# Will this change to a Trainium2 kernel pass its check?

The kernel runs 3 model parts in a row (internlm, longf, tinymoe) on the 8 cores of one Trainium2 chip. It is written with Tile and Bass and kept as a source tree under src/, which a build step joins into one file. The check builds it, runs it in the instruction-level simulator with the race detector on, and compares the outputs with a reference. The source before the change passes.

## The change

~~~diff
--- a/src/common/exchange.py
+++ b/src/common/exchange.py
@@ -9,18 +9,13 @@
         self.used += 1
         got = self.handle.remote_dma_broadcast_einops(out, src, remote_sem=sem, **pattern)
         self.handle.wait_inc(sem, got, acquire=[out])
-    def to_first(self, whole, landing, src):
+    def to_first(self, wholes, pairs):
         sem = self.handle.sems[self.used]
         self.used += 1
-        self.sent.append((sem, first.send(self.tc, self.handle, sem, landing, src), whole))
+        self.sent.append((sem, first.send(self.tc, self.handle, sem, pairs), wholes))
+        return self.sent[-1]
     def collect(self, store):
         first.collect(self.tc, self.handle, self.sent, store)
-    def gather_from(self, senders, out, src, pattern, landing):
-        sems = self.handle.sems[self.used : self.used + 2]
-        self.used += 2
-        got, gained = first.gather_from(self.tc, self.handle, senders, sems, out, src, pattern, landing)
-        self.handle.wait_inc(sems[0], got, acquire=[out[:, :senders]])
-        return sems[1], gained, out[:, senders:]
     def gather(self, out, src, pattern, **sizes):
         self._send(out, src, repeat=pattern, sizes=sizes)
     def scatter(self, out, src, pattern, **sizes):
--- a/src/common/first.py
+++ b/src/common/first.py
@@ -7,30 +7,25 @@
 def route(arm):
     phys = int(logical_to_physical_core_id(arm.logical - arm.logical % CORES, arm.node_id_4))
     return PhysicalAddress.from_phys(phys, node_id=arm.node_id_4), get_dma_mask_from_physical(arm.pa.phys, phys)
-def send(tc, handle, sem, landing, src):
-    gains = {}
+def send(tc, handle, sem, pairs):
+    gains = 0
     for rank, arm in arms(tc, ENGINE.Pool):
         if rank == 0:
-            handle.wait_entry_barrier(synchronizes=[landing(0)])
+            handle.wait_entry_barrier(synchronizes=[landing(0) for landing, _ in pairs])
             continue
         first, mask = route(arm)
-        handle.remote_dma(landing(rank), src, remote_sem=sem, pid=first.pnc, routing_id=first.rid, dma_engine_mask=mask)
-        gains[rank] = mask.bit_count()
-    return sum(gains.values())
-def gather_from(tc, handle, senders, sems, out, src, pattern, landing):
-    gains, got = 0, 0
-    for rank, arm in arms(tc, ENGINE.Pool):
-        if rank < senders:
-            got = handle.remote_dma_broadcast_einops(out, src, remote_sem=sems[0], repeat=pattern)
-        else:
-            first, mask = route(arm)
-            handle.remote_dma(landing(rank), src, remote_sem=sems[1], pid=first.pnc, routing_id=first.rid, dma_engine_mask=mask)
-            gains += mask.bit_count() if arm.logical < CORES else 0
-    return got * senders // CORES, gains
+        for landing, src in pairs:
+            handle.remote_dma(landing(rank), src, remote_sem=sem, pid=first.pnc, routing_id=first.rid, dma_engine_mask=mask)
+        gains += mask.bit_count() * len(pairs) if arm.logical < CORES else 0
+    return gains
+def on_first(tc, store):
+    for rank, _ in arms(tc, ENGINE.SP):
+        if rank == 0:
+            store()
 def collect(tc, handle, received, store):
     for rank, _ in arms(tc, ENGINE.Pool, ENGINE.SP, ENGINE.Activation):
         if rank == 0:
-            for sem, gain, landing in received:
-                handle.wait_inc(sem, gain, acquire=[landing])
+            for sem, gain, landings in received:
+                handle.wait_inc(sem, gain, acquire=landings)
             store()
 
--- a/src/common/program.py
+++ b/src/common/program.py
@@ -16,7 +16,7 @@
         self.turns = Banks(self.arena, [5, 4])
         self.mixes = Banks(self.arena, [5])
         self.heads = Banks(self.arena, [6, 7])
-        self.outputs = Banks(self.arena, [7])
+        self.outputs = Banks(self.arena, [7, 6])
         self.near = Banks(self.arena, [2, 3], width=2)
         self.scores = Banks(self.arena, [4, 5])
         self.sums = Banks(self.arena, [6, 7])
--- a/src/common/softmax.py
+++ b/src/common/softmax.py
@@ -1,13 +1,17 @@
 from src.common.types import ALU, FN, FREE
-def softmax(nc, weights, scores, scale, small):
-    low, bias, total, inverse = (small[:, n, :] for n in range(4))
+def exponents(nc, weights, scores, scale, small):
+    low, bias, total = (small[:, n, :] for n in range(3))
     for n, score in enumerate(scores):
         nc.vector.reduce_max(low[:, n : n + 1], score, axis=FREE, negate=True)
     nc.vector.tensor_single_scalar(bias, low, scale, ALU.mult)
     for n, score in enumerate(scores):
         one = slice(n, n + 1)
         nc.scalar.activation(weights[n], score, FN.Exp, bias=bias[:, one], scale=scale, accum_out=total[:, one])
-    nc.vector.reciprocal(inverse, total)
-    for n in range(len(scores)):
-        nc.vector.tensor_scalar_mul(weights[n], weights[n], inverse[:, n : n + 1])
+def normalize(nc, weights, small):
+    nc.vector.reciprocal(small[:, 3, :], small[:, 2, :])
+    for n, tile in enumerate(weights):
+        nc.vector.tensor_scalar_mul(tile, tile, small[:, 3, n : n + 1])
+def softmax(nc, weights, scores, scale, small):
+    exponents(nc, weights, scores, scale, small)
+    normalize(nc, weights, small)
 
--- a/src/internlm/attention.py
+++ b/src/internlm/attention.py
@@ -1,6 +1,6 @@
 from src.common.evac import copy
 from src.common.pe import chain, flip
-from src.common.softmax import softmax
+from src.common.softmax import exponents, normalize
 from src.common.types import BF16, F32, P
 from src.internlm.config import HEAD, QUERIES, SCALE, TILES
 BANK_TILES = 4
@@ -13,16 +13,22 @@
         k.nc.tensor.matmul(out[:, first:last, :], lhsT=query, rhs=keys[:, first:last, :], start=True, stop=last <= i)
     chain(k.nc, out[:, i, :], [(k.consts.ident[:], k.consts.upto[:])], start=False)
     return out
-def weigh(k, plan, i):
+def begin_weights(k, plan, i):
     scores = [score(k, plan, i, g)[:].rearrange("t j r -> t (j r)") for g in range(QUERIES)]
     tiles = plan.weighted[i] = [plan.weights.take() for _ in range(QUERIES)]
     flat = [t[:].rearrange("t j r -> t (j r)")[:, : (i + 1) * P] for t in tiles]
-    softmax(k.nc, flat, scores, SCALE, plan.small.take()[:])
+    plan.scored[i] = flat, plan.small.take()[:]
+    exponents(k.nc, flat, scores, SCALE, plan.scored[i][1])
+def end_weights(k, plan, i):
+    normalize(k.nc, *plan.scored[i])
+def weigh(k, plan, i):
+    begin_weights(k, plan, i)
+    end_weights(k, plan, i)
 def flip_weights(k, plan, i):
-    count, last = i + 1, i == TILES - 1
-    turned, turns = plan.weightsT.take(), k.pairs if last else k.turns
-    for g, engine in enumerate(("act" if last else "dve", "act")):
-        bank = turns.take("turn", [P, count, P], BF16)
+    count = i + 1
+    turned = plan.weightsT.take()
+    for g, engine in enumerate(("dve", "act")):
+        bank = k.turns.take("turn", [P, count, P], BF16)
         flip(k.nc, bank, [plan.weighted[i][g][:, j, :] for j in range(count)], k.consts.ident)
         copy(k.nc, engine, turned[:, :count, g, :], bank[:])
     plan.weighted[i] = turned
--- a/src/internlm/config.py
+++ b/src/internlm/config.py
@@ -11,6 +11,7 @@
 WEIGHTS = (("w_q", QUERIES * HEAD), ("w_k", HEAD), ("w_v", HEAD))
 CHUNKS = 2
 ANGLE_PARTS = (range(1), range(1, TILES))
-COLUMNS = 256
-READERS = 3
+READ = 768
+NEAR_COLUMNS = READ // 8
+FAR_COLUMNS = (WIDTH - READ) // 8
 
--- a/src/internlm/loads.py
+++ b/src/internlm/loads.py
@@ -1,6 +1,7 @@
 from src.common.stream import Load
 from src.common.types import P
 from src.internlm.config import ANGLE_PARTS, CHUNKS, QUERIES, STEPS, TILES, WEIGHTS
+from src.internlm.tokens import far_columns, near_columns
 def projection_loads(k, plan, c):
     size = STEPS // CHUNKS
     for (name, _), tile in zip(WEIGHTS, plan.w[c]):
@@ -21,7 +22,8 @@
     yield x[2]
     yield from angle_loads(k, plan, 1)
     yield from x[3:]
-def output_loads(k, plan):
-    src = k.ins["internlm_w_o"][:, :].rearrange("(r g p) n -> p r g n", g=QUERIES, p=P)
-    yield Load(plan.w_o, plan.w_o[:], src, "gpsimd")
+def output_loads(k, plan, core):
+    for tile, columns in ((plan.w_near, near_columns(core)), (plan.w_far, far_columns(core))):
+        src = k.ins["internlm_w_o"][:, columns].rearrange("(r g p) n -> p r g n", g=QUERIES, p=P)
+        yield Load(tile, tile[:], src, "gpsimd")
 
--- a/src/internlm/output.py
+++ b/src/internlm/output.py
@@ -1,19 +1,34 @@
-from src.common.first import collect
+from src.common.evac import copy
+from src.common.first import collect, on_first
 from src.common.pe import chain
-from src.common.types import ALU, CORES, F32, P
-from src.internlm.config import COLUMNS, QUERIES, READERS
-def project_out(k, link, plan, i):
-    out = k.outputs.take("proj", [P, COLUMNS], F32)
-    heads = [(r, g) for r in range(CORES) for g in range(QUERIES)]
-    chain(k.nc, out[:], [(plan.mix_all[i][:, r, g, :], plan.w_o[:, r, g, :]) for r, g in heads])
-    y = plan.y.take()
-    k.nc.vector.tensor_tensor(y[:], out[:], plan.x_own[:, i, :], ALU.add)
-    landing = lambda rank: plan.y_all[i][:, rank, :]
-    plan.landed[i] = link.gather_from(READERS, plan.y_all[i][:], y[:], "R t c -> S t R c", landing)
-def store_output(k, link, plan, tiles):
+from src.common.types import CORES, F32, P
+from src.internlm.config import QUERIES, READ
+def project_columns(k, plan, i, w, x):
+    out = k.outputs.take("proj", [P, x.shape[-1]], F32)
+    heads = [(plan.mix_all[i][:, r, g, :], w[:, r, g, :]) for r in range(CORES) for g in range(QUERIES)]
+    chain(k.nc, out[:], [(k.consts.ident[:], x), *heads])
+    return out
+def project_near(k, link, plan, i):
+    out, y = project_columns(k, plan, i, plan.w_near, plan.x_near[:, i, :]), plan.y.take()
+    copy(k.nc, "dve", y[:], out[:])
+    link.gather(plan.y_near[i][:], y[:], "R t c -> S t R c")
+def project_far(k, plan, i):
+    out = project_columns(k, plan, i, plan.w_far, plan.x_far[:, i, :])
+    copy(k.nc, "act", plan.y_far[i][:, 0, :], out[:])
+def send_far(link, plan, tiles):
+    def pair(i):
+        return lambda rank: plan.y_far[i][:, rank, :], plan.y_far[i][:, 0, :]
+    plan.landed[tiles] = link.to_first([plan.y_far[i][:, 1:, :] for i in tiles], [pair(i) for i in tiles])
+def store_near(k, plan, tiles):
     def store():
         for i in tiles:
-            rows = k.outs[0][i * P : (i + 1) * P, :]
-            k.nc.sync.dma_start(out=rows, in_=plan.y_all[i][:].rearrange("t r c -> t (r c)"))
-    collect(k.tc, link.handle, [plan.landed[i] for i in tiles], store)
+            rows = k.outs[0][i * P : (i + 1) * P, 0:READ]
+            k.nc.sync.dma_start(out=rows, in_=plan.y_near[i][:].rearrange("t r c -> t (r c)"))
+    on_first(k.tc, store)
+def store_far(k, link, plan, tiles):
+    def store():
+        for i in tiles:
+            rows = k.outs[0][i * P : (i + 1) * P, READ:]
+            k.nc.sync.dma_start(out=rows, in_=plan.y_far[i][:].rearrange("t r c -> t (r c)"))
+    collect(k.tc, link.handle, [plan.landed[tiles]], store)
 
--- a/src/internlm/plan.py
+++ b/src/internlm/plan.py
@@ -1,7 +1,7 @@
 from src.common.arena import A, B, C, D, Ring
 from src.common.memory import GATHERED, WORK, WORK_END, X_OWN, Y_ALL
 from src.common.types import BF16, CORES, F32, P
-from src.internlm.config import ANGLE_PARTS, CHUNKS, COLUMNS, HEAD, QUERIES, STEPS, TILES, TURNED, WEIGHTS, WIDTH
+from src.internlm.config import ANGLE_PARTS, CHUNKS, FAR_COLUMNS, HEAD, NEAR_COLUMNS, QUERIES, STEPS, TILES, TURNED, WEIGHTS, WIDTH
 ORDER = (1, 2, 3, 4, 0)
 class Plan:
     def __init__(self, k):
@@ -16,10 +16,16 @@
                 at += size * width * 2
         self.xT = Ring(a, "xT", [P, STEPS, P], BF16, D, 2, "attn1")
         self.mix_all = [a.sbuf("mix_all", [P, CORES, QUERIES, P], BF16, GATHERED + 4096 * i, "load-proj1") for i in tiles]
-        self.w_o = a.sbuf("w_o", [P, CORES, QUERIES, COLUMNS], BF16, D + 28_672, "load-proj1")
-        self.y = Ring(a, "y", [P, COLUMNS], BF16, B + 24_576, 3, "proj1-attn2")
-        self.x_own = a.sbuf("x_own", [P, TILES, COLUMNS], BF16, X_OWN, "load-proj1")
-        self.y_all = [a.sbuf("y_all", [P, CORES, COLUMNS], BF16, Y_ALL + 4096 * ORDER.index(i), "load-attn2") for i in tiles]
+        s = k.area(D + 28_672, D + 36_864)
+        self.w_near = s.take("w_near", [P, CORES, QUERIES, NEAR_COLUMNS], BF16, "load-proj1")
+        self.w_far = s.take("w_far", [P, CORES, QUERIES, FAR_COLUMNS], BF16, "load-proj1")
+        self.y = Ring(a, "y", [P, NEAR_COLUMNS], BF16, B + 24_576, 3, "proj1-attn2")
+        s = k.area(X_OWN, Y_ALL)
+        self.x_near = s.take("x_near", [P, TILES, NEAR_COLUMNS], BF16, "load-proj1")
+        self.x_far = s.take("x_far", [P, TILES, FAR_COLUMNS], BF16, "load-proj1")
+        at = [Y_ALL + 4096 * ORDER.index(i) for i in tiles]
+        self.y_near = [a.sbuf("y_near", [P, CORES, NEAR_COLUMNS], BF16, at[i], "load-attn2") for i in tiles]
+        self.y_far = [a.sbuf("y_far", [P, CORES, FAR_COLUMNS], BF16, at[i] + 1536, "load-attn2") for i in tiles]
         self.junk = Ring(a, "junk", [P, WIDTH], BF16, A + 24_576, 1, "load")
         self.gain_wide = a.sbuf("gain_wide", [P, STEPS], F32, A + 28_672, "load")
         s = k.area(WORK, WORK_END)
@@ -38,7 +44,7 @@
         self.weightsT = s.ring("weightsT", [P, TILES, QUERIES, P], BF16, 1, "attn1")
         self.small = s.ring("small", [P, 4, QUERIES], F32, 4, "attn1")
         self.mix = s.ring("mix", [P, QUERIES, P], BF16, 3, "attn1")
-        self.flipped, self.projected, self.heads, self.weighted, self.landed = {}, {}, {}, {}, {}
+        self.flipped, self.projected, self.heads, self.scored, self.weighted, self.landed = {}, {}, {}, {}, {}, {}
     def angles_of(self, i):
         part = next(n for n, tiles in enumerate(ANGLE_PARTS) if i in tiles)
         return [t[:, i - ANGLE_PARTS[part][0], :] for t in self.angles[part]]
--- a/src/internlm/tokens.py
+++ b/src/internlm/tokens.py
@@ -3,8 +3,12 @@
 from src.common.norms import inverse_root, mean_square
 from src.common.pe import flip
 from src.common.types import BF16, P
-from src.internlm.config import CHUNKS, COLUMNS, EPS, STEPS, WIDTH
+from src.internlm.config import CHUNKS, EPS, FAR_COLUMNS, NEAR_COLUMNS, READ, STEPS, WIDTH
 HALF = STEPS // 2
+def near_columns(core):
+    return bass.ds(core * NEAR_COLUMNS, NEAR_COLUMNS)
+def far_columns(core):
+    return bass.ds(core * FAR_COLUMNS + READ, FAR_COLUMNS)
 def fold_gain(k, plan, c):
     size = STEPS // CHUNKS
     if c == 0:
@@ -17,7 +21,8 @@
     one = slice(i, i + 1)
     mean_square(k.nc, plan.mean_square[:, one], plan.x[i][:], WIDTH, plan.junk.take()[:])
     inverse_root(k.nc, plan.root[:, one], plan.mean_square[:, one], EPS, k.consts.half[:])
-    k.nc.gpsimd.tensor_copy(plan.x_own[:, i, :], plan.x[i][:, bass.ds(core * COLUMNS, COLUMNS)])
+    k.nc.gpsimd.tensor_copy(plan.x_near[:, i, :], plan.x[i][:, near_columns(core)])
+    k.nc.gpsimd.tensor_copy(plan.x_far[:, i, :], plan.x[i][:, far_columns(core)])
 def flip_tokens(k, plan, i):
     xT = plan.flipped[i] = plan.xT.take()
     blocks = plan.x[i][:].rearrange("t (p s) -> t s p", s=STEPS)
--- a/src/longf/config.py
+++ b/src/longf/config.py
@@ -14,7 +14,6 @@
 EPS = 1e-5
 WINDOW = 128
 FIRST_TILE = 1
-SOURCE_CORES = 3
 NEAR = 96
 NEAR_TILES = 3
 NEAR_PARTS = (512, 256)
--- a/src/longf/own.py
+++ b/src/longf/own.py
@@ -43,7 +43,7 @@
         h, b = divmod(s, BLOCKS)
         k.nc.tensor.transpose(bank[h * OWN : (h + 1) * OWN, b, :], plan.total[:, s, :], k.consts.ident[:])
     norm(k, plan, plan.y, bank[:].rearrange("p b c -> p (b c)"), plan.mid, "m")
-    link.to_first(plan.midT_all[:], lambda rank: plan.midT_all[:, rank], plan.y[:].rearrange("p (s t) -> p s t", s=STEPS))
+    link.to_first([plan.midT_all[:]], [(lambda rank: plan.midT_all[:, rank], plan.y[:].rearrange("p (s t) -> p s t", s=STEPS))])
 def store_output(k, plan):
     rows = k.outs[1][:, :].rearrange("(r t) (h c) -> h t r c", t=OWN, h=2)
     for h in range(2):
--- a/src/longf/plan.py
+++ b/src/longf/plan.py
@@ -30,7 +30,7 @@
         self.scored, self.weighted, self.flipped = {}, {}, {}
     def _near(self, k):
         s = k.area(LATE, LATE + 24_576)
-        self.xT = s.ring("x2T", [P, STEPS, P], BF16, 2, "attn2")
+        self.xT = s.ring("x2T", [P, STEPS, P], BF16, 2, "attn2-crit2")
         self.near_mix = s.take("near_mix", [P, NEAR], BF16, "attn2-crit2")
         self.near_mix_all = s.take("near_mix_all", [P, CORES, NEAR], BF16, "attn2-crit2")
         self.near_mask = s.take("near_mask", [NEAR, NEAR_TILES * P], BF16, "attn2-crit2")
@@ -45,7 +45,6 @@
         self.near_total = s.take("near_total", [NEAR, columns], F32, "crit2")
         s = k.area(D + 1536, GATHERED)
         self.norms = s.take("norms", [P, len(NORMS), WIDTH], BF16, "attn2-ffn2")
-        self.xT_last = k.arena.sbuf("x2T_last", [P, STEPS, P], BF16, GATHERED + 10_240, "ffn2")
         s = k.area(WORK_END - 1760, WORK_END)
         self.near_y = s.take("near_y", [NEAR, WIDTH], BF16, "crit2-out")
         self.scratch = s.ring("scratch2", [P, 24], F32, 2, "crit2-ffn2")
--- a/src/longf/tokens.py
+++ b/src/longf/tokens.py
@@ -1,11 +1,11 @@
 from src.common.evac import copy
 from src.common.pe import cut, flip
 from src.common.types import BF16, P
-from src.longf.config import FIRST_TILE, SOURCE_CORES, STEPS, TILES
+from src.longf.config import FIRST_TILE, STEPS
 def rows_of(before, j):
-    return before.y_all[FIRST_TILE + j][:, 0:SOURCE_CORES, :].rearrange("t r c -> t (r c)")
+    return before.y_near[FIRST_TILE + j][:].rearrange("t r c -> t (r c)")
 def flip_tokens(k, plan, before, j):
-    plan.flipped[j] = plan.xT_last if j == TILES - 1 else plan.xT.take()
+    plan.flipped[j] = plan.xT.take()
     bank = k.flips.take("flip", [P, STEPS, P], BF16)
     flip(k.nc, bank, cut(rows_of(before, j)), k.consts.ident)
     return lambda: copy(k.nc, "dve", plan.flipped[j][:], bank[:])
--- a/src/main.py
+++ b/src/main.py
@@ -2,7 +2,7 @@
 from src.schedule import run
 EIGHT = ("core_a", "core_b", "hbm")
 def input_shard_spec():
-    columns = ("internlm_w_q", "internlm_w_k", "internlm_w_v", "internlm_w_o", "longf_w_up", "tinymoe_gates")
+    columns = ("internlm_w_q", "internlm_w_k", "internlm_w_v", "longf_w_up", "tinymoe_gates")
     experts = ("tinymoe_w_gate", "tinymoe_w_up", "tinymoe_w_down")
     spec = {name: (None, EIGHT) for name in columns} | {name: (EIGHT, None, None) for name in experts}
     return spec | {"longf_b_up": (EIGHT,), "longf_w_down": (EIGHT, None)}
--- a/src/schedule.py
+++ b/src/schedule.py
@@ -26,7 +26,7 @@
 from src.tinymoe.pipeline import Pipeline
 from src.tinymoe.plan import Plan as Plan3
 QUARTER = STEPS1 // 4
-LATER_SENDS = 14
+LATER_SENDS = 13
 class Schedule:
     def __init__(self, k):
         self.k, self.core, self.pool_core = k, k.nc.sync.partition_id(), k.nc.gpsimd.partition_id()
@@ -45,11 +45,11 @@
         self.k.stream.load(loads, self.mark)
     def begin(self):
         self.load(loads1.first_loads(self.k, self.one))
-        self.connect([t[:] for t in self.one.mix_all[:-1] + self.one.y_all[1:-1]], 3 * TILES1 - 5, spare=LATER_SENDS)
+        self.connect([t[:] for t in self.one.mix_all[:-1] + self.one.y_near[1:-1]], 2 * TILES1 - 3, spare=LATER_SENDS)
     def internlm(self):
         k, p = self.k, self.one
         return {
-            "load_w_o": lambda: self.load(loads1.output_loads(k, p)),
+            "load_w_o": lambda: self.load(loads1.output_loads(k, p, self.pool_core)),
             "stats": lambda i: tokens1.statistics(k, p, i, self.pool_core),
             "flip": lambda i: tokens1.flip_tokens(k, p, i),
             "fold": lambda c: tokens1.fold_gain(k, p, c),
@@ -57,16 +57,22 @@
             "turn": lambda i: qkv1.turn_heads(k, p, i),
             "flip_heads": lambda i: qkv1.flip_heads(k, p, i),
             "weigh": lambda i: attention1.weigh(k, p, i),
+            "begin_weights": lambda i: attention1.begin_weights(k, p, i),
+            "end_weights": lambda i: attention1.end_weights(k, p, i),
             "flip_weights": lambda i: attention1.flip_weights(k, p, i),
             "mix": lambda i: attention1.mix_values(k, self.link, p, i),
-            "output": lambda i: output1.project_out(k, self.link, p, i),
-            "store": lambda *tiles: output1.store_output(k, self.link, p, tiles),
+            "near_out": lambda i: output1.project_near(k, self.link, p, i),
+            "far_out": lambda i: output1.project_far(k, p, i),
+            "send_far": lambda *tiles: output1.send_far(self.link, p, tiles),
+            "store_near": lambda *tiles: output1.store_near(k, p, tiles),
+            "store_far": lambda *tiles: output1.store_far(k, self.link, p, tiles),
         }
     def longf(self):
         k, p = self.k, self.two
         def near_links():
-            last = (self.one.mix_all[-1], self.one.y_all[-1], self.one.y_all[0])
-            self.connect([t[:] for t in (p.near_mix_all, p.near_parts, p.near_sum, *last)], 8, "near")
+            one = self.one
+            arrivals = (p.near_mix_all, p.near_parts, p.near_sum, one.mix_all[-1], one.y_near[-1], one.y_near[0], *one.y_far)
+            self.connect([t[:] for t in arrivals], 7, "near")
         def last_links():
             arrivals = (p.mix_all, p.midT_all, p.parts, self.three.parts, self.three.y_all)
             self.connect([t[:] for t in arrivals], 6, "last")
--- a/src/score.py
+++ b/src/score.py
@@ -15,8 +15,13 @@
 weigh = step("weigh")
 flip_weights = step("flip_weights")
 mix = step("mix")
-output = step("output")
-store = step("store")
+begin_weights = step("begin_weights")
+end_weights = step("end_weights")
+near_out = step("near_out")
+far_out = step("far_out")
+send_far = step("send_far")
+store_near = step("store_near")
+store_far = step("store_far")
 late_consts = step("late_consts")
 near_consts = step("near_consts")
 flip2 = step("flip2")
@@ -49,33 +54,33 @@
 load_lift = step("load_lift")
 load_lower = step("load_lower")
 INTERNLM = (
-    stats(0), flip(0), stats(1), fold(0), fold(1), load_w_o(), load_biases(), load_rows(), load_lift(0),
+    stats(0), flip(0), stats(1), fold(0), fold(1), load_w_o(), load_biases(), load_rows(), load_lift(0, 0),
     project(0, 0), project(0, 1), flip(1), project(0, 2), project(0, 3), turn(0), stats(2), load_heads(),
     project(1, 0), project(1, 1), flip(2), project(1, 2), flip_heads(0), weigh(0), project(1, 3), turn(1), stats(3),
     project(2, 0), project(2, 1), flip_heads(1), flip_weights(0), flip(3), weigh(1), mix(0), project(2, 2), project(2, 3),
-    turn(2), late_consts(),
+    turn(2), stats(4), late_consts(),
     project(3, 0), flip_heads(2), flip_weights(1), project(3, 1), mix(1), weigh(2), flip(4), project(3, 2), project(3, 3),
     turn(3), flip_weights(2), project(4, 0), flip_heads(3), mix(2), weigh(3), project(4, 1), project(4, 2), project(4, 3),
-    flip_weights(3), mix(3), stats(4), output(1), output(2), turn(4), output(3),
+    flip_weights(3), turn(4), mix(3), flip_heads(4), begin_weights(4), near_out(1), near_out(2), end_weights(4), near_out(3),
 )
 CROSSING = (
-    links(0), flip2(0), flip2(1), flip_heads(4), weigh(4), project2(0), project2(1), flip_heads2(0), flip_heads2(1),
-    near_consts(),
+    links(0), near_consts(), flip2(0), project2(0), flip2(1), flip_heads2(0), project2(1), flip_weights(4), flip2(2), mark(1),
+    load_lift(0, 1, after=1), store_near(1, 2, 3), flip_heads2(1), project2(2), mix(4), flip_heads2(2),
 )
 LONGF = (
-    flip2(2), mark(1), load_lift(1, 0, after=1), store(1, 2, 3), project2(2), flip_heads2(2),
-    near_attend(0), flip_weights(4), near_attend(1), mix(4), near(0), near_attend(2), near_attend(3),
-    output(4), spread_norm(0), spread_norm(1), weigh2(0), output(0),
-    near(1), mark(2), load_lift(1, 1, after=2), load_lower(0, after=2), near(2), project2(3), near(3), near(4), near(5), near(6),
-    flip_heads2(3), weigh2(1), load_step_biases(), load_small(), flip_weights2(0), mix2(0),
-    near(7), links(1), spread_norm(2), spread_norm(3), weigh2(2), flip_weights2(1), mix2(1), load_own(),
-    near(8), load_lift(2, after=3), load_lower(1, after=3), store(4, 0), warm(2),
+    near_attend(0), near_attend(1), near(0), far_out(1), near_attend(2), near_attend(3),
+    near_out(4), spread_norm(0), spread_norm(1), weigh2(0), weigh2(1),
+    near(1), mark(2), load_lift(1, after=2), near(2), project2(3), far_out(2), far_out(3), near(3), near(4), near(5), near(6),
+    flip_heads2(3), weigh2(2), flip_weights2(0), mix2(0), flip_weights2(1), mix2(1), spread_norm(2), spread_norm(3),
+    far_out(4), far_out(0), near_out(0), load_step_biases(), load_small(),
+    near(7), send_far(0, 1, 2, 3, 4), links(1), weigh2(3), flip_weights2(2), mix2(2), load_own(),
+    near(8), load_lift(2, after=3), load_lower(0, after=3), load_lower(1, after=3), store_near(4, 0),
+    store_far(0, 1, 2, 3, 4), flip_weights2(3), mix2(3), own(0),
 )
 TINYMOE = (
-    tokens3(0), tokens3(1), lift(0, 0), flip_weights2(2), weigh2(3), lift(0, 1), mix2(2), tokens3(2), lift(0, 2),
-    flip_weights2(3), lift(0, 3), mix2(3), own(0), gate(0), load_lift(3), lift(1, 0, 1, 2, 3), gate(1), load_lift(4),
-    load_lower(2), lower(0), load_lower(3), own(1), expert(2), load_lower(4), own(2), expert(3), expert(4),
+    tokens3(0), tokens3(1), lift(0, 0), lift(0, 1), tokens3(2), lift(0, 2), lift(0, 3), gate(0), load_lift(3), own(1),
+    lift(1), gate(1), own(2), lower(0), load_lower(2), load_lift(4), expert(2), load_lower(3), load_lower(4),
     own_lift(0), own_lift(1), own_lift(2), own_lower(0), own_lower(1), own_lower(2), own_lower(3), own_lower(4),
-    own_lower(5), own(3), lower(4), finish(0), own(4), finish(1), finish(2),
+    own_lower(5), own(3), expert(3), expert(4), own(4), lower(4), finish(0), finish(1), finish(2),
 )
 
--- a/src/tinymoe/output.py
+++ b/src/tinymoe/output.py
@@ -14,7 +14,7 @@
 def finish(k, link, plan):
     with k.nc.allow_low_precision(reason="sum of eight in f32, rounded once to the output type"):
         k.nc.vector.tensor_reduce(plan.total[:], plan.parts[:].rearrange("t r c -> t c r"), FREE, ALU.add)
-    link.to_first(plan.y_all[:], lambda rank: plan.y_all[:, rank, :], plan.total[:])
+    link.to_first([plan.y_all[:]], [(lambda rank: plan.y_all[:, rank, :], plan.total[:])])
 def store(k, plan):
     columns = k.outs[2][:, :].rearrange("t (r c) -> t r c", r=CORES)
     k.nc.sync.dma_start(out=columns[:, 0, :], in_=plan.total[:])
--- a/src/tinymoe/plan.py
+++ b/src/tinymoe/plan.py
@@ -1,5 +1,5 @@
 from src.common.arena import A, B, C, D
-from src.common.memory import GATHERED, WORK, WORK_END, Y_ALL
+from src.common.memory import GATHERED, WORK, WORK_END
 from src.common.types import BF16, CORES, F32, P
 from src.tinymoe.config import COLUMNS, EXPERTS, HIDDEN, HIDDEN_STEPS, SOURCE_WIDTH, STEPS, TOKENS, WIDTH
 MATRIX = 12_288
@@ -18,21 +18,19 @@
             self.gate.append(a.sbuf("gate", [P, STEPS, HIDDEN], BF16, lift, lift_life))
             self.up.append(a.sbuf("up", [P, STEPS, HIDDEN], BF16, lift + MATRIX, lift_life))
             self.down.append(a.sbuf("down", [P, HIDDEN_STEPS, WIDTH], BF16, lower, lower_life))
-        s = k.area(Y_ALL, Y_ALL + 12_288)
+        s = k.area(WORK + 2048, WORK_END - 1760)
+        self.junk = a.sbuf("junk3", [TOKENS, SOURCE_WIDTH], BF16, s.at, "ffn2")
+        self.gated = s.ring("gated", [P, HIDDEN_STEPS, TOKENS], F32, 2, "moe-moe2")
+        self.lifted = s.ring("lifted", [P, HIDDEN_STEPS, TOKENS], F32, 2, "moe-moe2")
         self.hT = s.take("hT", [P, STEPS, TOKENS], BF16, "moe-moe2")
         self.root = s.take("root3", [P, TOKENS], F32, "moe-moe2")
         self.factor = s.take("factor", [P, EXPERTS, TOKENS], F32, "moe-moe2")
-        self.gated = s.ring("gated", [P, HIDDEN_STEPS, TOKENS], F32, 2, "moe-moe2")
-        self.lifted = s.ring("lifted", [P, HIDDEN_STEPS, TOKENS], F32, 2, "moe-moe2")
-        self.hidden = s.ring("hidden3", [P, HIDDEN_STEPS, TOKENS], BF16, 2, "moe-moe2")
-        s = k.area(WORK + 13_824, WORK_END - 1760)
         self.mean_square = s.take("mean_square3", [TOKENS, 1], F32, "moe")
         self.scale = s.take("scale3", [TOKENS, 1], F32, "moe")
         self.high = s.take("high", [TOKENS, 1], BF16, "moe")
         self.low = s.take("low", [TOKENS, 1], F32, "moe")
         self.scales = s.take("scales", [TOKENS, 2, TOKENS], BF16, "moe")
-        self.junk = a.sbuf("junk3", [TOKENS, SOURCE_WIDTH], BF16, D, "moe")
-        s = k.area(Y_ALL - 256, Y_ALL)
+        self.hidden = k.area(D, D + 1536).ring("hidden3", [P, HIDDEN_STEPS, TOKENS], BF16, 2, "moe-moe2")
         self.gain = s.take("gain3", [P, STEPS // 2, 2], BF16, "attn2-moe2")
         self.gates = s.take("gates", [TOKENS, EXPERTS], BF16, "attn2-moe2")
         s = k.area(GATHERED, GATHERED + 10_240)
~~~

## Review

The change moves tiles in SBUF, regroups remote sends, and rewrites the score order. Nothing has been read yet. How does arena.py place tiles and check overlaps between lifetimes such as "moe" and "ffn2"?

~~~text
$ cat -n src/common/arena.py | sed -n '1,64p'
1	from math import prod
2	from src.common.types import BYTES
3	SLOT = 36_864
4	A, B, C, D = (n * SLOT for n in range(4))
5	SMALL = 4 * SLOT
6	END = 212_800
7	BANK = 2048
8	PHASES = ("load", "attn1", "proj1", "attn2", "crit2", "ffn2", "moe", "moe2", "out")
9	def size_of(shape, dtype):
10	    return -(-prod(shape[1:]) * BYTES[dtype] // 32) * 32
11	class Arena:
12	    def __init__(self, tc, stack):
13	        self.pool = stack.enter_context(tc.sbuf_pool(name="arena", bufs=1))
14	        self.banks = stack.enter_context(tc.psum_pool(name="banks", bufs=1))
15	        self.spots = []
16	        self.count = 0
17	    def fresh(self, name):
18	        self.count += 1
19	        return f"{name}_{self.count}"
20	    def claim(self, name, at, size, life):
21	        first, last = (PHASES.index(x) for x in (life.split("-") * 2)[:2])
22	        assert at % 32 == 0 and at + size <= END, (name, at, size)
23	        for other, lo, hi, since, until in self.spots:
24	            clash = at < hi and lo < at + size and first <= until and since <= last
25	            assert not clash, f"{name} and {other} share bytes"
26	        self.spots.append((name, at, at + size, first, last))
27	    def put(self, name, shape, dtype, at):
28	        label = self.fresh(name)
29	        return self.pool.tile(list(shape), dtype, name=label, tag=label, offset=at)
30	    def sbuf(self, name, shape, dtype, at, life):
31	        self.claim(name, at, size_of(shape, dtype), life)
32	        return self.put(name, shape, dtype, at)
33	    def psum(self, name, shape, dtype, bank):
34	        assert bank + -(-prod(shape[1:]) * BYTES[dtype] // BANK) <= 8, name
35	        label = self.fresh(name)
36	        return self.banks.tile(list(shape), dtype, name=label, tag=label, offset=bank * BANK)
37	class Area:
38	    def __init__(self, arena, start, end):
39	        self.arena, self.at, self.end = arena, start, end
40	    def _room(self, name, shape, dtype, count=1):
41	        at = self.at
42	        self.at += size_of(shape, dtype) * count
43	        assert self.at <= self.end, f"{name} ends at {self.at}, past {self.end}"
44	        return at
45	    def take(self, name, shape, dtype, life):
46	        return self.arena.sbuf(name, shape, dtype, self._room(name, shape, dtype), life)
47	    def ring(self, name, shape, dtype, count, life):
48	        return Ring(self.arena, name, shape, dtype, self._room(name, shape, dtype, count), count, life)
49	class Banks:
50	    def __init__(self, arena, banks, width=1):
51	        self.arena, self.places, self.turn = arena, banks[::width], 0
52	    def take(self, name, shape, dtype):
53	        bank = self.places[self.turn % len(self.places)]
54	        self.turn += 1
55	        return self.arena.psum(name, shape, dtype, bank)
56	class Ring:
57	    def __init__(self, arena, name, shape, dtype, at, count, life):
58	        self.arena, self.name, self.shape, self.dtype, self.at, self.count, self.turn = arena, name, list(shape), dtype, at, count, 0
59	        self.size = size_of(shape, dtype)
60	        arena.claim(name, at, self.size * count, life)
61	    def take(self):
62	        at = self.at + self.size * (self.turn % self.count)
63	        self.turn += 1
64	        return self.arena.put(self.name, self.shape, self.dtype, at)
~~~

arena.py places tiles at fixed offsets; claim refuses two tiles whose bytes and phase ranges both intersect, and a Ring hands out a new tile per turn. How does schedule.py turn the score into orders, links and marks?

~~~text
$ cat -n src/schedule.py | sed -n '26,105p'
26	from src.tinymoe.pipeline import Pipeline
27	from src.tinymoe.plan import Plan as Plan3
28	QUARTER = STEPS1 // 4
29	LATER_SENDS = 14
30	class Schedule:
31	    def __init__(self, k):
32	        self.k, self.core, self.pool_core = k, k.nc.sync.partition_id(), k.nc.gpsimd.partition_id()
33	        self.one, self.two, self.three = Plan1(k), Plan2(k), Plan3(k)
34	        self.links = ExitStack()
35	        self.link = self.mark = None
36	        self.steps = self.internlm() | self.longf() | self.tinymoe()
37	    def connect(self, outs, sends, stream=None, spare=0):
38	        self.links.close()
39	        self.link = self.links.enter_context(exchange(self.k.tc, outs, sends, stream, spare))
40	    def play(self, steps):
41	        for step in steps:
42	            self.mark = step.after
43	            self.steps[step.name](*step.numbers)
44	    def load(self, loads):
45	        self.k.stream.load(loads, self.mark)
46	    def begin(self):
47	        self.load(loads1.first_loads(self.k, self.one))
48	        self.connect([t[:] for t in self.one.mix_all[:-1] + self.one.y_all[1:-1]], 3 * TILES1 - 5, spare=LATER_SENDS)
49	    def internlm(self):
50	        k, p = self.k, self.one
51	        return {
52	            "load_w_o": lambda: self.load(loads1.output_loads(k, p)),
53	            "stats": lambda i: tokens1.statistics(k, p, i, self.pool_core),
54	            "flip": lambda i: tokens1.flip_tokens(k, p, i),
55	            "fold": lambda c: tokens1.fold_gain(k, p, c),
56	            "project": lambda i, q: qkv1.project(k, p, i, range(q * QUARTER, (q + 1) * QUARTER)),
57	            "turn": lambda i: qkv1.turn_heads(k, p, i),
58	            "flip_heads": lambda i: qkv1.flip_heads(k, p, i),
59	            "weigh": lambda i: attention1.weigh(k, p, i),
60	            "flip_weights": lambda i: attention1.flip_weights(k, p, i),
61	            "mix": lambda i: attention1.mix_values(k, self.link, p, i),
62	            "output": lambda i: output1.project_out(k, self.link, p, i),
63	            "store": lambda *tiles: output1.store_output(k, self.link, p, tiles),
64	        }
65	    def longf(self):
66	        k, p = self.k, self.two
67	        def near_links():
68	            last = (self.one.mix_all[-1], self.one.y_all[-1], self.one.y_all[0])
69	            self.connect([t[:] for t in (p.near_mix_all, p.near_parts, p.near_sum, *last)], 8, "near")
70	        def last_links():
71	            arrivals = (p.mix_all, p.midT_all, p.parts, self.three.parts, self.three.y_all)
72	            self.connect([t[:] for t in arrivals], 6, "last")
73	        group = attention2.near_group()
74	        tile = attention2.tile_group
75	        near_steps = (
76	            lambda: near.begin_projection(k, p, self.one),
77	            lambda: near.end_projection(k, p),
78	            lambda: near.norm_mid(k, p, tokens2.flip_tokens(k, p, self.one, TILES2 - 1)),
79	            lambda: near.flip_mid(k, p),
80	            lambda: near.lift(k, p),
81	            lambda: near.begin_lower(k, p),
82	            lambda: near.lower(k, self.link, p),
83	            lambda: near.sum_parts(k, self.link, p),
84	            lambda: near.finish(k, p),
85	        )
86	        near_attention = (
87	            lambda: attention2.score_heads(k, p, group),
88	            lambda: attention2.soften(k, p, group),
89	            lambda: attention2.flip_weights(k, p, group),
90	            lambda: (attention2.mix_values(k, p, group, p.near_mix[:]), attention2.gather_near(self.link, p)),
91	        )
92	        own_steps = (
93	            lambda: attention2.scatter_own(self.link, p),
94	            lambda: own.project(k, p),
95	            lambda: own.gather_mid(k, self.link, p),
96	            lambda: own.scatter_parts(self.link, p),
97	            lambda: own.finish(k, self.link, p),
98	        )
99	        return {
100	            "mark": lambda n: k.marks.pass_by(k.nc.tensor, n),
101	            "late_consts": lambda: k.consts.late(),
102	            "warm": lambda n: keep_warm(k.nc, k.flips.take("warm", [P, 512], F32)[:], p.w_o[:, 0, 0:512], 2 * n),
103	            "near_consts": lambda: near.constants(k, p),
104	            "spread_norm": lambda n: near.spread_norm(k, p, n),
105	            "flip2": lambda j: tokens2.flip_tokens(k, p, self.one, j)(),
~~~

How does the remainder of schedule.py run the steps, and what does it do after the score ends?

~~~text
$ cat -n src/schedule.py | sed -n '106,166p'
106	            "project2": lambda j: qkv2.project(k, p, j),
107	            "flip_heads2": lambda j: qkv2.flip_heads(k, p, j),
108	            "links": lambda n: (near_links, last_links)[n](),
109	            "load_heads": lambda: self.load(loads2.head_loads(k, p, self.pool_core)),
110	            "load_biases": lambda: self.load(loads2.bias_loads(k, p, self.core)),
111	            "load_rows": lambda: self.load(loads2.row_loads(k, p)),
112	            "load_step_biases": lambda: self.load(loads2.step_bias_loads(k, p)),
113	            "load_own": lambda: loads2.load_own_rows(k, p, self.one),
114	            "weigh2": lambda j: attention2.weigh(k, p, tile(j)),
115	            "flip_weights2": lambda j: attention2.flip_weights(k, p, tile(j)),
116	            "mix2": lambda j: attention2.mix_values(k, p, tile(j), p.mix[:, j * 128 : (j + 1) * 128]),
117	            "near_attend": lambda n: near_attention[n](),
118	            "near": lambda n: near_steps[n](),
119	            "own": lambda n: own_steps[n](),
120	            "own_lift": lambda f: own.lift(k, p, f),
121	            "own_lower": lambda s: own.lower(k, p, s),
122	        }
123	    def tinymoe(self):
124	        k, p = self.k, self.three
125	        rows = self.two.near_y[:]
126	        sums, hidden = {}, {}
127	        def lift(x, *quarters):
128	            for quarter in quarters or range(4):
129	                experts3.lift(k, p, x, quarter, sums.setdefault(x, []))
130	        def gate(x):
131	            hidden[x] = experts3.gate(k, p, x, sums[x])
132	        pipeline = Pipeline(k.tc)
133	        def step(x):
134	            hidden[x] = pipeline.step(k, p, x, hidden[x - 1], self.sums)
135	        def lower(x):
136	            if x == 0:
137	                self.sums = experts3.output_banks(k)
138	            experts3.lower(k, p, x, hidden[x], self.sums)
139	        token_steps = (
140	            lambda: tokens3.flip_tokens(k, p, rows),
141	            lambda: tokens3.scales(k, p, rows),
142	            lambda: tokens3.factors(k, p),
143	        )
144	        last_steps = (
145	            lambda: (output3.partial(k, p, self.sums, rows), output3.scatter(self.link, p)),
146	            lambda: output3.finish(k, self.link, p),
147	            lambda: self.link.collect(lambda: (own.store_output(k, self.two), output3.store(k, p))),
148	        )
149	        return {
150	            "load_small": lambda: self.load(loads3.small_loads(k, p)),
151	            "load_lift": lambda x, *which: self.load(loads3.lift_loads(k, p, x, which or (0, 1))),
152	            "load_lower": lambda x: self.load(loads3.lower_loads(k, p, x)),
153	            "tokens3": lambda n: token_steps[n](),
154	            "lift": lift,
155	            "gate": gate,
156	            "lower": lower,
157	            "expert": step,
158	            "finish": lambda n: last_steps[n](),
159	        }
160	def run(tc, ins, outs, stack):
161	    with tc.manual_schedule():
162	        s = Schedule(Program(tc, ins, outs, stack))
163	        s.begin()
164	        for steps in (score.INTERNLM, score.CROSSING, score.LONGF, score.TINYMOE):
165	            s.play(steps)
166	        s.links.close()
~~~

schedule.py showed that links(1) replaces self.link before store_far runs, so store_far waits through the handle of the "last" exchange on a semaphore taken from the "near" one. What does exchange.py do on close and how are semaphores counted?

~~~text
$ cat -n src/common/exchange.py | sed -n '1,31p'
1	from contextlib import contextmanager
2	from src.common import first
3	from src.common.types import CHIP
4	class Exchange:
5	    def __init__(self, tc, handle, spare):
6	        self.tc, self.handle, self.used, self.sent = tc, handle, spare, []
7	    def _send(self, out, src, **pattern):
8	        sem = self.handle.sems[self.used]
9	        self.used += 1
10	        got = self.handle.remote_dma_broadcast_einops(out, src, remote_sem=sem, **pattern)
11	        self.handle.wait_inc(sem, got, acquire=[out])
12	    def to_first(self, whole, landing, src):
13	        sem = self.handle.sems[self.used]
14	        self.used += 1
15	        self.sent.append((sem, first.send(self.tc, self.handle, sem, landing, src), whole))
16	    def collect(self, store):
17	        first.collect(self.tc, self.handle, self.sent, store)
18	    def gather_from(self, senders, out, src, pattern, landing):
19	        sems = self.handle.sems[self.used : self.used + 2]
20	        self.used += 2
21	        got, gained = first.gather_from(self.tc, self.handle, senders, sems, out, src, pattern, landing)
22	        self.handle.wait_inc(sems[0], got, acquire=[out[:, :senders]])
23	        return sems[1], gained, out[:, senders:]
24	    def gather(self, out, src, pattern, **sizes):
25	        self._send(out, src, repeat=pattern, sizes=sizes)
26	    def scatter(self, out, src, pattern, **sizes):
27	        self._send(out, src, rearrange=pattern, sizes=sizes)
28	@contextmanager
29	def exchange(tc, outs, sends, stream=None, spare=0):
30	    with tc.collective(replica_groups=CHIP, shared_outs=outs, sems=sends + spare, stream=stream) as handle:
31	        yield Exchange(tc, handle, spare)
~~~

The diff edits the plan of longf at xT and xT_last, which share regions with tiles of internlm. What offsets and lives do all tiles of src/longf/plan.py have?

~~~text
$ cat -n src/longf/plan.py | sed -n '1,70p'
1	from src.common.arena import D
2	from src.common.memory import BIASES, EARLY, GATHERED, LATE, WEIGHTS2, WORK, WORK_END, X_OWN, Y_ALL
3	from src.common.types import BF16, CORES, F32, P
4	from src.longf.config import HALF, HEADS, HIDDEN_STEPS, NEAR, NEAR_TILES, NORMS, OWN, QKV, ROWS, STEPS, TILES, TOKENS, WIDTH
5	class Plan:
6	    def __init__(self, k):
7	        a = k.arena
8	        s = k.area(WEIGHTS2, X_OWN)
9	        self.w_qkv = s.take("w2_qkv", [P, STEPS, QKV], BF16, "load-attn2")
10	        self.w_o = s.take("w2_o", [P, STEPS, WIDTH], BF16, "load-ffn2")
11	        self.w_up = s.take("w2_up", [P, STEPS, HIDDEN_STEPS * P], BF16, "load-ffn2")
12	        self.w_down = s.take("w2_down", [P, HIDDEN_STEPS, WIDTH], BF16, "load-ffn2")
13	        s = k.area(BIASES, WORK)
14	        self.rows = s.take("rows", [ROWS, WIDTH], BF16, "load-ffn2")
15	        self.b_up = s.take("b_up", [HIDDEN_STEPS, P], BF16, "load-ffn2")
16	        self._attention(k)
17	        self._near(k)
18	        self._own(k)
19	    def _attention(self, k):
20	        s = k.area(EARLY, LATE)
21	        self.weights = s.ring("weights2", [P, 3, P], BF16, 4, "attn2-crit2")
22	        self.weightsT = s.ring("weights2T", [P, 3, P], BF16, 4, "attn2-crit2")
23	        self.small = s.ring("small2", [P, 4, HEADS], F32, 4, "attn2-crit2")
24	        self.qkv = s.take("qkv2", [P, TILES, QKV], BF16, "attn2-crit2")
25	        self.qkT = s.take("qk2T", [P, 2, TOKENS], BF16, "attn2-crit2")
26	        s = k.area(WORK, WORK_END - 1760)
27	        self.mix = s.take("mix2", [P, TOKENS], BF16, "attn2-ffn2")
28	        self.mix_all = s.take("mix2_all", [P, CORES, OWN], BF16, "attn2-ffn2")
29	        self.near_wide = s.take("near_wide", [NEAR, WIDTH], BF16, "crit2")
30	        self.scored, self.weighted, self.flipped = {}, {}, {}
31	    def _near(self, k):
32	        s = k.area(LATE, LATE + 24_576)
33	        self.xT = s.ring("x2T", [P, STEPS, P], BF16, 2, "attn2")
34	        self.near_mix = s.take("near_mix", [P, NEAR], BF16, "attn2-crit2")
35	        self.near_mix_all = s.take("near_mix_all", [P, CORES, NEAR], BF16, "attn2-crit2")
36	        self.near_mask = s.take("near_mask", [NEAR, NEAR_TILES * P], BF16, "attn2-crit2")
37	        self.picks = [s.take("pick", [P, NEAR], BF16, "attn2-crit2") for _ in range(2)]
38	        self.near_hidden = s.take("near_hidden", [P, HIDDEN_STEPS, NEAR], BF16, "crit2")
39	        self.near_mid = s.take("near_mid", [NEAR, WIDTH], BF16, "crit2")
40	        self.near_midT = s.take("near_midT", [P, STEPS, NEAR], BF16, "crit2")
41	        self.near_part = s.take("near_part", [NEAR, WIDTH], BF16, "crit2")
42	        columns = WIDTH // CORES
43	        self.near_parts = s.take("near_parts", [NEAR, CORES, columns], BF16, "attn2-crit2")
44	        self.near_sum = s.take("near_sum", [NEAR, CORES, columns], F32, "attn2-crit2")
45	        self.near_total = s.take("near_total", [NEAR, columns], F32, "crit2")
46	        s = k.area(D + 1536, GATHERED)
47	        self.norms = s.take("norms", [P, len(NORMS), WIDTH], BF16, "attn2-ffn2")
48	        self.xT_last = k.arena.sbuf("x2T_last", [P, STEPS, P], BF16, GATHERED + 10_240, "ffn2")
49	        s = k.area(WORK_END - 1760, WORK_END)
50	        self.near_y = s.take("near_y", [NEAR, WIDTH], BF16, "crit2-out")
51	        self.scratch = s.ring("scratch2", [P, 24], F32, 2, "crit2-ffn2")
52	    def _own(self, k):
53	        s = k.area(Y_ALL + 12_288, BIASES)
54	        self.part = s.take("part2", [P, CORES, STEPS, OWN], BF16, "ffn2")
55	        self.mid = s.take("mid2", [P, HALF], BF16, "ffn2")
56	        self.midT = s.take("mid2T", [P, STEPS, OWN], BF16, "ffn2")
57	        s = k.area(X_OWN, Y_ALL)
58	        self.sum = s.take("sum2", [P, HALF], F32, "ffn2")
59	        self.total = s.take("total2", [P, STEPS, OWN], BF16, "ffn2")
60	        s = k.area(WEIGHTS2, WEIGHTS2 + 4608)
61	        self.hidden = s.take("hidden2", [P, HIDDEN_STEPS, TOKENS], BF16, "ffn2-out")
62	        self.wide = s.take("wide2", [P, HALF], BF16, "ffn2-out")
63	        self.y = s.take("y2", [P, HALF], BF16, "ffn2-out")
64	        s = k.area(GATHERED + 12_288, GATHERED + 20_480)
65	        self.midT_all = s.take("mid2T_all", [P, CORES, STEPS, OWN], BF16, "attn2-ffn2")
66	        self.x_own = s.take("x2_own", [P, HALF], BF16, "attn2-ffn2")
67	        self.biases = s.take("biases", [P, HIDDEN_STEPS + STEPS], BF16, "attn2-ffn2")
68	        self.eighth = s.take("b_down_eighth", [P, STEPS], F32, "attn2-ffn2")
69	        s = k.area(D + 28_672, D + 36_864)
70	        self.parts = s.take("parts2", [P, CORES, STEPS * OWN], BF16, "attn2-ffn2")
~~~

arena.py checks bytes and phases but not the order of steps, so hazards to work through are: a step order that contradicts a life, store_far waiting through the later handle, and counts of semaphores. Where do exact mentions of tile overlap, release or slot order stand in the docs of Tile?

~~~text
$ grep -rnE 'overlap|alias|released|release of|manual_schedule|stale' docs
(library or docs, not printed)
~~~

The grep pointed to docs/trainium-docs/programming-models/02-tile.md lines 36 to 69. What does the page say of overlaps, release, collectives and reuse of a semaphore?

~~~text
$ cat -n docs/trainium-docs/programming-models/02-tile.md | sed -n '34,113p'
(library or docs, not printed)
~~~

02-tile.md lines 46 to 65 showed that overlapping tiles are ordered by waits: the later tile's first write comes after the last use of the earlier tile. The new score moves such uses. Which banks do weigh2, flip_weights2 and mix2 hold, and how many slots of the rings weights2 and small2 are live when weigh2 runs ahead of flip_weights2 in the new order?

~~~text
$ cat -n src/longf/attention.py | sed -n '1,61p'
1	from dataclasses import dataclass
2	from src.common.evac import copy
3	from src.common.pe import chain, flip
4	from src.common.softmax import softmax
5	from src.common.types import BF16, F32, P
6	from src.longf.config import HEAD, HEADS, NEAR, NEAR_TILES, SCALE, TILES
7	@dataclass(frozen=True)
8	class Group:
9	    queries: slice
10	    count: int
11	    keys: range
12	def near_group():
13	    return Group(slice(1, 2 * NEAR, 2), NEAR, range(NEAR_TILES))
14	def tile_group(j):
15	    return Group(slice(j * P, (j + 1) * P), P, range(max(0, j - 1), min(TILES, j + 2)))
16	def masks(k, plan, group):
17	    if group.count == NEAR:
18	        return [(0, plan.near_mask)]
19	    own = group.queries.start // P
20	    return [(n * P, k.consts.since if key < own else k.consts.upto) for n, key in enumerate(group.keys) if key != own]
21	def score(k, plan, group, h):
22	    width = len(group.keys) * P
23	    out = k.scores.take("score2", [group.count, width], F32)
24	    mine = slice(h * HEAD, (h + 1) * HEAD)
25	    keys = plan.qkT[mine, 1, group.keys[0] * P : (group.keys[-1] + 1) * P]
26	    k.nc.tensor.matmul(out[:], lhsT=plan.qkT[mine, 0, group.queries], rhs=keys, start=True, stop=False)
27	    adds = masks(k, plan, group)
28	    for last, (at, mask) in enumerate(adds, 1):
29	        pair = (k.consts.ident[: group.count, : group.count], mask[:])
30	        chain(k.nc, out[:, at : at + mask.shape[-1]], [pair], start=False, stop=last == len(adds))
31	    return out
32	def score_heads(k, plan, group):
33	    plan.scored[group] = [score(k, plan, group, h)[:] for h in range(HEADS)]
34	def soften(k, plan, group):
35	    tiles = plan.weighted[group] = [plan.weights.take() for _ in range(HEADS)]
36	    flat = [t[: group.count].rearrange("t j r -> t (j r)")[:, : len(group.keys) * P] for t in tiles]
37	    softmax(k.nc, flat, plan.scored[group], SCALE, plan.small.take()[: group.count])
38	def weigh(k, plan, group):
39	    score_heads(k, plan, group)
40	    soften(k, plan, group)
41	def flip_weights(k, plan, group):
42	    turned = []
43	    for h, engine in enumerate(("dve", "act")):
44	        bank = k.flips.take("flip", [P, len(group.keys), group.count], BF16)
45	        weights = plan.weighted[group][h]
46	        flip(k.nc, bank, [weights[: group.count, n, :] for n in range(len(group.keys))], k.consts.ident)
47	        turned.append(plan.weightsT.take())
48	        copy(k.nc, engine, turned[h][:, : len(group.keys), : group.count], bank[:])
49	    plan.weighted[group] = turned
50	def mix_values(k, plan, group, out):
51	    sums = k.sums.take("mix2", [P, group.count], F32)
52	    for h in range(HEADS):
53	        at = 2 * HEADS * HEAD + h * HEAD
54	        turned = plan.weighted[group][h]
55	        pairs = [(plan.qkv[:, key, at : at + HEAD], turned[:, n, : group.count]) for n, key in enumerate(group.keys)]
56	        chain(k.nc, sums[h * HEAD : (h + 1) * HEAD, :], pairs)
57	    copy(k.nc, "act", out, sums[:])
58	def gather_near(link, plan):
59	    link.gather(plan.near_mix_all[:], plan.near_mix[:], "R e t -> S e R t")
60	def scatter_own(link, plan):
61	    link.scatter(plan.mix_all[:], plan.mix[:], "R e (S t) -> S e R t")
~~~

attention.py lines 35 to 49 show soften taking two of the four weights2 slots and flip_weights reading them; in the new score weigh2(2) is the fourth pair, on the slots of weigh2(0), yet stands ahead of flip_weights2(0). Where is the rule for such a write in a manual schedule?

~~~text
$ grep -rnE 'manual_schedule|Deadlock detected|[Mm]anual schedule|traced order|trace order' docs/trainium-docs/programming-models/02-tile.md
(library or docs, not printed)
~~~

02-tile.md line 206 showed one case that stops the compile in a manual-schedule region: a needed pool slot that nothing but a later instruction of the same engine frees; weigh2(2) writes on scalar and vector, while the slots are freed by PE flips, so it is not directly that case, and a cycle over several engines stays open. Where does lib set wait_inc, remote_dma, and the entry barrier of a collective handle?

~~~text
$ grep -rnE 'def (wait_inc|remote_dma|wait_entry_barrier|collective|_release_sems|remote_dma_broadcast_einops)\b' lib/concourse
(library or docs, not printed)
~~~

The grep pointed to lib/concourse/tile.py line 727 for wait_inc. What does wait_inc do with a semaphore of an exchange already closed, with its acquire list, and with the count?

~~~text
$ cat -n lib/concourse/tile.py | sed -n '727,806p'
(library or docs, not printed)
~~~

tile.py lines 745 to 767 showed that arms may announce different totals, and that wait_inc may follow the closed exchange if it still precedes the next collective on its slot or with its token (on trn2 it may come later too, under further conditions), so store_far stands if neither slot nor token has been taken before it. junk3 now lies at WORK + 2048 under gated, where near_wide also lay. Which step of tinymoe's tokens.py writes junk3 and which tiles does it read, relative to lift(0) and gate(0)?

~~~text
$ cat -n src/tinymoe/tokens.py | sed -n '1,28p'
1	from src.common.norms import inverse_root, mean_square
2	from src.common.pe import chain, flip
3	from src.common.types import ALU, BF16, F32, P
4	from src.tinymoe.config import EPS, EXPERTS, SOURCE_WIDTH, STEPS, TOKENS
5	SOURCE_STEPS = SOURCE_WIDTH // P
6	def flip_tokens(k, plan, rows):
7	    bank = k.flips.take("flip", [P, SOURCE_STEPS, TOKENS], BF16)
8	    flip(k.nc, bank, [rows[:, P * (n - n % 2) + n % 2 : P * (n - n % 2) + 2 * P : 2] for n in range(SOURCE_STEPS)], k.consts.ident)
9	    for n in range(STEPS):
10	        k.nc.vector.tensor_scalar_mul(plan.hT[:, n, :], bank[:, n % SOURCE_STEPS, :], plan.gain[:, n // 2, n % 2 : n % 2 + 1])
11	def scales(k, plan, rows):
12	    nc = k.nc
13	    mean_square(nc, plan.mean_square[:], rows, SOURCE_WIDTH, plan.junk[:])
14	    inverse_root(nc, plan.scale[:], plan.mean_square[:], EPS, k.consts.half[:TOKENS, :])
15	    nc.vector.tensor_copy(plan.high[:], plan.scale[:])
16	    nc.vector.tensor_tensor(plan.low[:], plan.scale[:], plan.high[:], ALU.subtract)
17	    for n, part in enumerate((plan.high, plan.low)):
18	        nc.vector.tensor_scalar_mul(plan.scales[:, n, :], k.consts.ident[:TOKENS, :TOKENS], part[:])
19	def factors(k, plan):
20	    nc = k.nc
21	    both = [plan.scales[:, n, :] for n in range(2)]
22	    root = k.sums.take("root", [P, TOKENS], F32)
23	    chain(nc, root[:], [(k.consts.one[:TOKENS, :].to_broadcast([TOKENS, P]), scale) for scale in both])
24	    nc.vector.tensor_copy(plan.root[:], root[:])
25	    factor = k.sums.take("factor", [P, EXPERTS, TOKENS], F32)
26	    for x in range(EXPERTS):
27	        chain(nc, factor[:, x, :], [(plan.gates[:, x : x + 1].to_broadcast([TOKENS, P]), scale) for scale in both])
28	    nc.vector.tensor_copy(plan.factor[:], factor[:])
~~~

junk3 is written in scales, ahead of gate(0). Longf's flip_heads and tinymoe's load order stayed unread. Does the changed kernel pass the check?

## Verdict

1. The change splits w_o, x and y into near and far columns, sends the far part in one set, and reorders the score.
2. SBUF: claim in arena.py compares bytes and phases; 1536 + 2560 = 4096 per y pair, 3072 + 5120 = 8192 for w. far_out(0) and near_out(0) precede load_step_biases and links(1), whose tiles reuse mix_all and w_far. hidden3 fills D to D + 1536; junk3 is written in tokens3(1), before gate(0).
3. weights2 has four slots; weigh2(2) gets those of weigh2(0) ahead of flip_weights2(0). This risk weighs most. Exp on scalar waits for PE transposes that depend on weights already normalized; the case of 02-tile.md line 206, a slot that nothing but a later instruction of the same ordered engine frees, is not directly met, so a stall, likely no cycle.
4. Semaphores: the first exchange uses 4 + 3 = 7, near 7 (mix, near_mix, near_out(4), near(6), near_out(0), near(7), send_far), last 6; 13 spares match 7 + 6. store_far waits after links(1), which tile.py allows while no later exchange has taken its slot or its token (on trn2 also later, under further conditions); both likely distinct.
5. Open: bank use in longf's flip_heads, the index order in lift_loads, and completion of far sends before part2 overwrites y_far; each likely unaffected.

Forecast: passes.

## The check

~~~text
tile_stack_internlm_longf_tinymoe.py: 38 modules, 1377 lines
Relative error of output 0 in the simulator: 3.731e-03
Relative error of output 1 in the simulator: 7.226e-03
Relative error of output 2 in the simulator: 8.276e-03
1 passed
~~~

## What the pass rests on

The changed kernel passed. weigh2(2) precedes flip_weights2(0) on the same weights2 slots, and the PE flips of both heads can run since k.flips has two banks. Does any other user of k.flips hold two of its tiles at once?

~~~text
$ grep -rnE 'flips|weights2"|weigh2\(2\)|flip_weights2\(0\)' src
src/tinymoe/tokens.py:7:    bank = k.flips.take("flip", [P, SOURCE_STEPS, TOKENS], BF16)
src/score.py:33:flip_weights2 = step("flip_weights2")
src/score.py:74:    flip_heads2(3), weigh2(2), flip_weights2(0), mix2(0), flip_weights2(1), mix2(1), spread_norm(2), spread_norm(3),
src/schedule.py:108:            "warm": lambda n: keep_warm(k.nc, k.flips.take("warm", [P, 512], F32)[:], p.w_o[:, 0, 0:512], 2 * n),
src/schedule.py:121:            "flip_weights2": lambda j: attention2.flip_weights(k, p, tile(j)),
src/internlm/tokens.py:30:        bank = k.flips.take("flip", [P, HALF, P], BF16)
src/internlm/qkv.py:34:    bank = k.flips.take("flip", [P, TURNED, P], BF16)
src/common/program.py:13:        self.flips = Banks(self.arena, [0, 1])
src/longf/tokens.py:9:    bank = k.flips.take("flip", [P, STEPS, P], BF16)
src/longf/near.py:39:    bank = k.flips.take("flip", [P, STEPS, NEAR], BF16)
src/longf/plan.py:21:        self.weights = s.ring("weights2", [P, 3, P], BF16, 4, "attn2-crit2")
src/longf/attention.py:44:        bank = k.flips.take("flip", [P, len(group.keys), group.count], BF16)
src/longf/qkv.py:12:    bank = k.flips.take("flip", [P, 2, P], BF16)
~~~

Of the printed takes of k.flips, internlm/tokens.py line 30 is indented as if in a loop, and longf/tokens.py line 9 copies later. With one bank instead of two, does the loop copy each bank out before the next take?

~~~text
$ cat -n src/internlm/tokens.py | sed -n '26,32p'
26	def flip_tokens(k, plan, i):
27	    xT = plan.flipped[i] = plan.xT.take()
28	    blocks = plan.x[i][:].rearrange("t (p s) -> t s p", s=STEPS)
29	    for half, engine in enumerate(("dve", "act")):
30	        bank = k.flips.take("flip", [P, HALF, P], BF16)
31	        flip(k.nc, bank, [blocks[:, half * HALF + s, :] for s in range(HALF)], k.consts.ident)
32	        copy(k.nc, engine, xT[:, half * HALF : (half + 1) * HALF, :], bank[:])
~~~

internlm/tokens.py lines 29 to 32 copy each bank out before the next take, so one bank would still serve that loop as long as nothing ahead of the copy on its engine waits for the next flip. For weigh2(2) ahead of flip_weights2(0) the second bank lets both heads be flipped with no copy between. Does the build still find an order with bank 0 alone?

The new score puts weigh2(2) ahead of flip_weights2(0), though both heads' weights2 slots are reused. The two banks of k.flips guard this: PE can transpose both heads before any copy. With one bank, the second head's transpose waits for the vector copy of the first, which stands behind the normalizing multiplies of weigh2(2) on vector; those wait for the second head's Exp on scalar, which needs the slot that transpose frees. Tile's scheduler should refuse this cycle at the build.

~~~diff
--- a/src/common/program.py
+++ b/src/common/program.py
@@ -10,7 +10,7 @@
         self.consts = Consts(self.nc, Area(self.arena, SMALL, CONSTANTS_END))
         self.marks = Marks(tc)
         self.stream = Stream(tc, self.marks)
-        self.flips = Banks(self.arena, [0, 1])
+        self.flips = Banks(self.arena, [0])
         self.pairs = Banks(self.arena, [2, 3])
         self.wide = Banks(self.arena, [2, 3, 4, 5], width=2)
         self.turns = Banks(self.arena, [5, 4])
~~~

Deadlock at the build: Tile's scheduler reports scalar and PE instructions of weigh2(2) and flip_weights2(0) waiting for a weights2 slot and a flip bank, before any core runs.

~~~text
tile_stack_internlm_longf_tinymoe.py: 38 modules, 1377 lines
E   concourse.bass_interp.DeadlockException: Deadlock detected!
E   Tile flip_273_1552 (needed by I-1553, InstMatmult from src/common/pe.py:10) is waiting for a slot of tag 'flip_273' (without tag= or offset=, a tile's tag is its name) of pool 'banks' (bufs=1); live tiles on the bytes of that tag's free slots: flip_271_1547.
E   Tile weights2_269_1537 (needed by I-1543, InstActivation from src/common/softmax.py:9) is waiting for a slot of tag 'weights2_269' (without tag= or offset=, a tile's tag is its name) of pool 'arena' (bufs=1); live tiles on the bytes of that tag's free slots: weights2_249_1355.
E   If tiles on the same bytes must be live at the same time, give one of them other bytes, for example with offset= or a larger ring window.
Core 0 deadlocked waiting for tile slot flip_273_1552 (space=PSUM, bytes=262144, tag=Some("flip_273_banks_100")) in I-1553
Core 0 deadlocked waiting for tile slot weights2_269_1537 (space=SB, bytes=98304, tag=Some("weights2_269_arena_97")) in I-1543
(cores stuck: [0]; every core's waits and its program are in check.log)
1 failed
~~~

## Why

In the changed score weigh2(2) stands ahead of flip_weights2(0) but takes the weights2 slots that weigh2(0) filled, so its Exp waits for PE transposes written later. With banks 0 and 1 in k.flips (src/common/program.py) both heads can be transposed before either copy, and the kernel passed. With bank 0 alone the build stopped: a Matmult waited for flip_273 while flip_271 was live, and an Activation waited for weights2_269 while weights2_249 was live. The runs do not isolate the regrouped sends, the semaphore spares or the moved SBUF tiles. In these runs, placing weigh2(2) ahead of the flips that free its weights2 slots held with two flip banks, and failed with one, where the second flip needed a copy standing behind weigh2(2) on vector.

Read before the verdict: src/common/arena.py:1-64, src/schedule.py:26-105, src/schedule.py:106-166, src/common/exchange.py:1-31, src/longf/plan.py:1-70, docs/trainium-docs/programming-models/02-tile.md:34-113, src/longf/attention.py:1-61, lib/concourse/tile.py:727-806, src/tinymoe/tokens.py:1-28.
